# Will this change to a Trainium2 kernel pass its check?

The kernel runs 3 model parts in a row (siglip, confl, internlm) on the 8 cores of one Trainium2 chip. It is written with Tile and Bass and kept as a source tree under src/, which a build step joins into one file. The check builds it, runs it in the instruction-level simulator with the race detector on, and compares the outputs with a reference. The source before the change passes.

## The change

~~~diff
--- a/src/common/norm.py
+++ b/src/common/norm.py
@@ -1,11 +1,11 @@
 from concourse import mybir
-from src.common.order import aps, banks, sems, table
+from src.common.order import aps, banks, busy, sems, table
 OP, AF = mybir.AluOpType, mybir.ActivationFunctionType
 def over(row, K, W):
     return row.unsqueeze(1).to_broadcast([128, K, W])
 def spread(cols, W):
     return cols.unsqueeze(2).to_broadcast([128, cols.shape[1], W])
-def ln_columns(e, name, x, xm, K, W, gain, bias, eps, outs, t, bank, used, after):
+def ln_columns(e, x, xm, K, W, gain, bias, eps, outs, t, bank, used, after, spare=None):
     nc, c, A = e.nc, e.c, e.A
     pe, dv, ac = sems(e, "pe", "dv", "ac")
     D, cut = K * 128, K // 2
@@ -24,10 +24,14 @@
         (ac, 3 + on_act[0]): aps(*used["out"][0]), (ac, na - 1): aps(t.cen, t.cb, c.rs, *used["out"][1], *used["cols"]),
         (ac, na): aps(c.scrap),
     }
+    if spare is not None:
+        done[(pe, 3)] = banks(e, spare)
     with e.tc.tile_critical(done=done):
         for k in range(K):
             op = nc.tensor.matmul(mean, lhsT=c.ones_b[:], rhs=xm[:, k, :], start=k == 0, stop=k == K - 1)
         op.then_inc(pe, 1)
+        if spare is not None:
+            busy(e, spare, 4)
         nc.vector.wait_ge(pe, 1)
         for i, (a, b) in enumerate(half):
             nc.vector.scalar_tensor_tensor(cen[:, a:b, :], over(mean, b - a, W), -1.0 / D, x[:, a:b, :], op0=OP.mult, op1=OP.add).then_inc(dv, 1)
@@ -37,6 +41,8 @@
             for k in range(a, b):
                 op = nc.tensor.matmul(var, lhsT=c.ones_b[:], rhs=sq[:, k, :], start=k == 0, stop=k == K - 1)
         op.then_inc(pe, 1)
+        if spare is not None:
+            busy(e, spare, 8).then_inc(pe, 1)
         nc.scalar.wait_ge(pe, 2)
         nc.scalar.activation(rs, var, AF.Sqrt, bias=c.eps[:, eps : eps + 1], scale=1.0 / D).then_inc(ac, 1)
         nc.vector.wait_ge(ac, 3)
--- a/src/common/order.py
+++ b/src/common/order.py
@@ -12,12 +12,15 @@
     return [e.sem[n] for n in names]
 def table(e, func):
     return e.nc.scalar.activation(e.c.scrap[:, 1:2], e.c.scrap[:, 0:1], func)
+def busy(e, bank, n):
+    ones = e.c.ones_b
+    for _ in range(n):
+        op = e.nc.tensor.matmul(e.A.f32(bank, 512), lhsT=ones[:], rhs=ones[:, 0:1].to_broadcast([128, 512]), start=True, stop=True)
+    return op
 def keep_warm(e, bank, n):
-    pe, ones = e.sem["pe"], e.c.ones_b
-    with e.tc.tile_critical(done={(pe, 1): [ones[:], *banks(e, bank)]}):
-        for _ in range(n):
-            op = e.nc.tensor.matmul(e.A.f32(bank, 512), lhsT=ones[:], rhs=ones[:, 0:1].to_broadcast([128, 512]), start=True, stop=True)
-        op.then_inc(pe, 1)
+    pe = e.sem["pe"]
+    with e.tc.tile_critical(done={(pe, 1): [e.c.ones_b[:], *banks(e, bank)]}):
+        busy(e, bank, n).then_inc(pe, 1)
 def aps(*tensors):
     return [t[:] for t in tensors]
 def banks(e, *numbers):
--- a/src/common/proj.py
+++ b/src/common/proj.py
@@ -1,7 +1,7 @@
 from concourse import mybir
 from src.common.order import aps, banks, sems, table
 OP, AF = mybir.AluOpType, mybir.ActivationFunctionType
-def project(e, name, K, W, w, xb, out, copy, bank, used, recv=None, bias=None, src=None):
+def project(e, K, W, w, xb, out, copy, bank, used, recv=None, bias=None, src=None):
     nc, c, A = e.nc, e.c, e.A
     pe, dv, ac = sems(e, "pe", "dv", "ac")
     cut = K // 2
@@ -41,7 +41,7 @@
         for k in range(n):
             nc.tensor.transpose(ps[:, k, :], src[:, (k0 + k) * 128 : (k0 + k + 1) * 128], c.ident_b[0:W, 0:W])
         nc.vector.tensor_tensor(out[:, k0 : k0 + n, :], ps, bias[:, k0 : k0 + n].unsqueeze(2).to_broadcast([128, n, W]), OP.add)
-def back(e, name, src, K, W, out, bank, used):
+def back(e, src, K, W, out, bank, used):
     nc, c, A = e.nc, e.c, e.A
     pe, ac = sems(e, "pe", "ac")
     groups = [(k, min(8, K - k)) for k in range(0, K, 8)]
--- a/src/confl/conv.py
+++ b/src/confl/conv.py
@@ -10,10 +10,10 @@
 def gate(e):
     nc, s, A = e.nc, e.cf, e.A
     used = {"x": [s.xa, s.xaw], "out": [[s.hw0], [s.hw1]], "cols": [s.cols]}
-    norm.ln_columns(e, "cf_c_ln", s.xa, s.xaw, K, WW, vec(s, "g_c"), vec(s, "b_c"), 1, [s.hw0, s.hw1], Wide(s), [4, 5], used, AF.Sigmoid)
+    norm.ln_columns(e, s.xa, s.xaw, K, WW, vec(s, "g_c"), vec(s, "b_c"), 1, [s.hw0, s.hw1], Wide(s), [4, 5], used, AF.Sigmoid, spare=6)
     pe, dv, ac = sems(e, "pe", "dv", "ac")
     done = {
-        (pe, 4): aps(s.pw1, s.hw0, s.hw1, s.rows2, e.c.ident_b) + banks(e, 0, 1, 2, 3), (ac, 2): aps(s.sig) + banks(e, 0, 2),
+        (pe, 4): aps(s.pw1a, s.pw1b, s.hw0, s.hw1, s.rows2, e.c.ident_b) + banks(e, 0, 1, 2, 3), (ac, 2): aps(s.sig) + banks(e, 0, 2),
         (dv, 4): aps(s.sig, s.u, e.c.edge) + banks(e, 1, 3),
     }
     with e.tc.tile_critical(done=done):
@@ -24,7 +24,7 @@
                     m = 8 * i + 4 * g + j
                     for k in range(K):
                         h = (s.hw0, s.hw1)[k // 4][:, k % 4, :]
-                        nc.tensor.matmul(ps[:, j, :], lhsT=s.pw1[:, k, m * 128 : (m + 1) * 128], rhs=h, start=k == 0, stop=False)
+                        nc.tensor.matmul(ps[:, j, :], lhsT=(s.pw1a, s.pw1b)[k // 4][:, k % 4, m * 128 : (m + 1) * 128], rhs=h, start=k == 0, stop=False)
                     pick = e.c.ident_b[0:16, m : m + 1].to_broadcast([16, WW])
                     op = nc.tensor.matmul(ps[:, j, :], lhsT=s.rows2[0:16, :], rhs=pick, start=False, stop=True)
                 op.then_inc(pe, 1)
@@ -58,9 +58,9 @@
     nc, s = e.nc, e.cf
     nc.gpsimd.tensor_tensor(s.xb[:], s.xa[:, :, PAD : PAD + W], norm.spread(vec(s, "b_pw2"), W), OP.add)
     used = {"x": [s.cv, s.xm], "out": [[s.hn0], [s.hn1]], "cols": [s.cols]}
-    norm.ln_columns(e, "cf_dw_ln", s.cv, s.xm, K, W, vec(s, "g_dw"), vec(s, "b_dw"), 1, [s.hn0, s.hn1], s, [4, 5], used, AF.Silu)
+    norm.ln_columns(e, s.cv, s.xm, K, W, vec(s, "g_dw"), vec(s, "b_dw"), 1, [s.hn0, s.hn1], s, [4, 5], used, AF.Silu, spare=6)
     for i, hn in enumerate((s.hn0, s.hn1)):
         nc.scalar.activation(s.us[:, 4 * i : 4 * i + 4, :], hn[:], AF.Silu)
     used = {"src": [s.us], "x": [s.xb], "cols": [], "out": [s.xf], "copy": [s.xm]}
-    proj.project(e, "cf_pw2", K, W, s.pw2, s.xb, s.xf, s.xm, [2, 3], used, src=s.us)
+    proj.project(e, K, W, s.pw2, s.xb, s.xf, s.xm, [2, 3], used, src=s.us)
 
--- a/src/confl/load.py
+++ b/src/confl/load.py
@@ -49,9 +49,11 @@
     e.stream.load(s.wqkv, [(s.wqkv[:, :, j * 128 : (j + 1) * 128], blocks(i["confl_w_" + n])) for j, n in enumerate("qkv")])
 def weights_out(e):
     e.stream.whole((e.cf.wo, blocks(e.ins["confl_w_o"])))
-def weights_conv(e):
-    s, i = e.cf, e.ins
-    e.stream.whole((s.pw1, blocks(i["confl_w_pw1"])), (s.pw2, blocks(i["confl_w_pw2"])))
+def weights_pw1(e, half):
+    w = (e.cf.pw1a, e.cf.pw1b)[half]
+    e.stream.whole((w, blocks(e.ins["confl_w_pw1"])[:, 4 * half : 4 * half + 4, :]))
+def weights_pw2(e):
+    e.stream.whole((e.cf.pw2, blocks(e.ins["confl_w_pw2"])))
 def weights_ffn2(e):
     s, i = e.cf, e.ins
     e.stream.whole((s.f2up, blocks(i["confl_w_f2up"])), (s.f2down, blocks(i["confl_w_f2down"])))
--- a/src/confl/out.py
+++ b/src/confl/out.py
@@ -4,11 +4,12 @@
 from src.confl.ffn import vec
 AF = mybir.ActivationFunctionType
 def output(e):
-    nc, s = e.nc, e.cf
+    s = e.cf
     used = {"x": [s.xf, s.xm], "out": [[s.yT], [s.yT]], "cols": [s.cols]}
     outs = [s.yT[:, 0:4, :], s.yT[:, 4:8, :]]
-    norm.ln_columns(e, "cf_out_ln", s.xf, s.xm, K, W, vec(s, "g_out"), vec(s, "b_out"), 1, outs, s, [1, 2], used, AF.Exp)
-    proj.back(e, "cf_back", s.yT, K, W, s.yn, [5], {"src": s.yT, "out": s.yn})
+    norm.ln_columns(e, s.xf, s.xm, K, W, vec(s, "g_out"), vec(s, "b_out"), 1, outs, s, [1, 2], used, AF.Exp)
+    proj.back(e, s.yT, K, W, s.yn, [5], {"src": s.yT, "out": s.yn})
     e.X.gather(s.yall[:], s.yn[:])
-    nc.sync.dma_start(out=e.outs[1].rearrange("(r p) f -> p r f", p=64), in_=s.yall[:])
+def store(e):
+    e.nc.sync.dma_start(out=e.outs[1].rearrange("(r p) f -> p r f", p=64), in_=e.cf.yall[:])
 
--- a/src/confl/plan.py
+++ b/src/confl/plan.py
@@ -16,7 +16,8 @@
     "f1down": (W_B + 8192, [128, 4, 1024], BF),
     "wqkv": (W_C, [128, K, 384], BF),
     "wo": (W_C + 6144, [128, K, 1024], BF),
-    "pw1": (W_A + 16384, [128, K, 2048], BF),
+    "pw1a": (W_A + 16384, [128, 4, 2048], BF),
+    "pw1b": (W_A + 32768, [128, 4, 2048], BF),
     "pw2": (W_B, [128, K, 1024], BF),
     "f2up": (W_C, [128, K, 512], BF),
     "f2down": (W_C + 8192, [128, 4, 1024], BF),
@@ -31,7 +32,7 @@
     "hall1": (ACT + 13312, [128, 8, 4 * W], BF),
     **{f"hid{m}": (ACT + 22528 + 1024 * m, [128, 512], BF) for m in range(4)},
     "rall": (ACT + 18432, [128, 8, W], F32),
-    "xm": (ACT + 50432, [128, K, W], BF),
+    "xm": (ACT + 50464 - 32, [128, K, W], BF),
     "cb": (ACT + 51456, [128, K, W], BF),
     **{f"send{i}": (ACT + 27648 + 3072 * i, [128, 8, 192 if i < 2 else 128], BF) for i in range(3)},
     **{f"recv{i}": (ACT + 36864 + 3072 * i, [128, 8, 192 if i < 2 else 128], BF) for i in range(3)},
@@ -61,8 +62,8 @@
     "cbw": (ACT + 23776, [128, K, WW], BF),
     "hw0": (ACT + 25024, [128, 4, WW], BF),
     "hw1": (ACT + 25664, [128, 4, WW], BF),
-    "yT": (ACT + 47264, [128, K, W], BF),
-    "yn": (ACT + 48384, [64, 1024], BF),
+    "yT": (ACT + 31744, [128, K, W], BF),
+    "yn": (ACT + 48416, [64, 1024], BF),
     "yall": (MID, [64, 8, 1024], BF),
 }
 
--- a/src/confl/proj.py
+++ b/src/confl/proj.py
@@ -16,5 +16,5 @@
     s = e.cf
     used = {"src": [s.mixr, s.mixT], "x": [s.xw], "cols": [s.cols2], "out": [s.xa], "copy": [s.xaw]}
     bv = s.cols2[:, COL2["b_v"] : COL2["b_v"] + 8]
-    proj.project(e, "cf_proj", K, WW, s.wo, s.xw, s.xa, s.xaw, [0, 1, 2, 3], used, recv=s.mixr[:].rearrange("p r f -> p (r f)"), bias=bv, src=s.mixT)
+    proj.project(e, K, WW, s.wo, s.xw, s.xa, s.xaw, [0, 1, 2, 3], used, recv=s.mixr[:].rearrange("p r f -> p (r f)"), bias=bv, src=s.mixT)
 
--- a/src/internlm/load.py
+++ b/src/internlm/load.py
@@ -1,15 +1,19 @@
-from src.common import consts
 from src.common.stream import blocks
-def rows(e):
-    s, i = e.il, e.ins
-    e.stream.rows(s.rows, [(i["internlm_g_a"][:], 16, 128)])
-def vectors(e):
-    consts.columns(e, 6, e.il.cols, e.il.rows, 16)
+def gains(e):
+    s = e.il
+    e.stream.load(s.g16, [(s.g16[:, 8 * h : 8 * h + 8], e.ins["internlm_g_a"][1024 * h : 1024 * h + 1024].rearrange("(p j) -> p j", j=8)) for h in range(2)])
+    e.nc.gpsimd.tensor_copy(s.cols[:], s.g16[:])
 def angles(e):
     s = e.il
     e.stream.whole(*[(t, e.ins["internlm_" + n][:, :].to_broadcast([128, 64])) for n, t in (("cos", s.cos), ("sin", s.sin))])
-def weights(e):
+def weights_qkv(e):
     s, i = e.il, e.ins
-    e.stream.load(s.wqkv, [(s.wqkv[:, :, a : a + w], blocks(i["internlm_w_" + n])) for n, a, w in (("q", 0, 256), ("k", 256, 128), ("v", 384, 128))])
-    e.stream.whole((s.wo, blocks(i["internlm_w_o"])))
+    parts = []
+    for n, a, w in (("q", 0, 256), ("k", 256, 128), ("v", 384, 128)):
+        for half in range(2):
+            src = i["internlm_w_" + n][1024 * half : 1024 * half + 1024, :].rearrange("(p j) f -> p j f", j=8)
+            parts.append((s.wqkv[:, 8 * half : 8 * half + 8, a : a + w], src))
+    e.stream.load(s.wqkv, parts)
+def weights_out(e):
+    e.stream.whole((e.il.wo, blocks(e.ins["internlm_w_o"])))
 
--- a/src/internlm/plan.py
+++ b/src/internlm/plan.py
@@ -1,7 +1,7 @@
 from src.common.arena import ACT, BF, CONST, F32, KT, MID, W_A, W_C
 W_B_FREE = MID + 16384
 PLAN = {
-    "rows": (MID + 11520, [128, 128], BF),
+    "g16": (W_A + 49408, [128, 16], BF),
     "cols": (CONST + 5952, [128, 16], F32),
     "cos": (W_A + 49152, [128, 64], BF),
     "sin": (W_A + 49280, [128, 64], BF),
--- a/src/internlm/qkv.py
+++ b/src/internlm/qkv.py
@@ -15,6 +15,7 @@
     nc, s, A, y1 = e.nc, e.il, e.A, e.cf.yall
     pe, dv, ac, po = sems(e, "pe", "dv", "ac", "po")
     ssq = s.small[0:64, 0:2]
+    xn = s.xn[:].rearrange("p r (f j) -> p r f j", j=8)
     done = {
         (ac, 2): aps(y1), (ac, 3): aps(s.hT1, *s.stats) + banks(e, 1), (dv, 3): aps(y1, *s.stats), (dv, 4): aps(s.hT0) + banks(e, 0),
         (po, 1): aps(e.c.mhalf, *s.stats), (pe, 2): aps(s.xn, e.c.ident_b) + banks(e, 0, 1),
@@ -34,7 +35,7 @@
             for r in range(2):
                 nc.tensor.wait_ge(dv, 2 + r)
                 for k in range(4):
-                    op = nc.tensor.transpose(ps[:, k, r, :], s.xn[:, r, (4 * i + k) * 128 : (4 * i + k + 1) * 128], e.c.ident_b[0:64, 0:64])
+                    op = nc.tensor.transpose(ps[:, k, r, :], xn[:, r, :, 4 * i + k], e.c.ident_b[0:64, 0:64])
             op.then_inc(pe, 1)
         nc.vector.wait_ge(pe, 1)
         nc.vector.tensor_copy(s.hT0[:], A.bf(0, 4, 128)).then_inc(dv, 1)
--- a/src/schedule.py
+++ b/src/schedule.py
@@ -9,72 +9,78 @@
     sg_load.vectors(e)
     sg_load.weights(e)
     cf_load.rows(e)
-    il_load.rows(e)
     consts.edges(e)
     cf_load.weights_ffn1(e)
     sg_qkv.qkv(e)
     sg_attn.attention(e)
     sg_proj.residual_in(e)
     sg_ffn.prepare(e)
-    keep_warm(e, 6, 6)
+    keep_warm(e, 6, 3)
     sg_proj.project(e)
     cf_load.vectors(e)
-    il_load.vectors(e)
     cf_load.rotary(e)
     cf_ffn.prepare(e, "f1", e.cf.f1up, 6)
     e.stream.after(e.sg.hall1)
     cf_load.weights_qkv(e)
     cache.load_values(e, range(0, 2))
-    keep_warm(e, 7, 6)
     sg_ffn.up(e)
     cf_load.diagonals(e, range(0, 4))
     sg_ffn.down(e)
     cf_qkv.prepare(e)
-    keep_warm(e, 6, 6)
     sg_ffn.total(e)
 def confl(e):
     cf_ffn.norm_first(e)
-    sg_ffn.output(e)
-    keep_warm(e, 7, 12)
-    il_load.angles(e)
+    keep_warm(e, 7, 6)
+    e.stream.after(e.cf.hall1)
+    cf_load.weights_out(e)
+    cf_load.weights_pw1(e, 0)
     cf_ffn.first(e)
     cf_load.diagonals(e, range(4, 8))
-    keep_warm(e, 6, 10)
+    keep_warm(e, 6, 8)
     cf_ffn.total(e)
     cf_qkv.halo(e)
     cf_qkv.normed(e)
-    keep_warm(e, 7, 12)
+    keep_warm(e, 7, 8)
     e.stream.after(e.cf.hall1)
-    cf_load.weights_out(e)
-    cf_load.weights_conv(e)
+    cf_load.weights_pw1(e, 1)
+    cf_load.weights_pw2(e)
+    cache.load_keys(e, range(0, 8))
     cf_qkv.qkv(e)
     cf_attn.attention(e)
     cf_proj.window(e)
-    keep_warm(e, 7, 8)
+    keep_warm(e, 7, 6)
     cf_proj.project(e)
     e.stream.after(e.cf.mixr)
     cf_load.weights_ffn2(e)
-    cache.load_keys(e, range(0, 16))
+    cache.load_keys(e, range(8, 16))
     conv.gate(e)
     cache.load_values(e, range(2, 4))
+    il_load.gains(e)
+    il_load.angles(e)
+    il_load.weights_qkv(e)
     cf_ffn.prepare(e, "f2", e.cf.f2up, 0)
     conv.taps(e)
     conv.finish(e)
     e.pid_dve = e.nc.vector.partition_id()
     cf_ffn.norm_second(e)
-    cache.turn_keys(e, range(0, 6))
-    e.stream.after(e.cf.hall1)
-    il_load.weights(e)
+    cache.turn_keys(e, range(0, 3))
     cf_ffn.second(e)
-    cache.turn_keys(e, range(6, 9))
+    cache.turn_keys(e, range(3, 7))
+    il_qkv.merge(e, range(0, 4))
     cf_ffn.total(e)
-    il_qkv.merge(e, range(0, 8))
+    il_load.weights_out(e)
     cf_out.output(e)
-    cache.turn_keys(e, range(9, 16))
+    sg_ffn.turned(e)
+    cache.turn_keys(e, range(7, 13))
+    il_qkv.merge(e, range(4, 8))
 def internlm(e):
     il_qkv.norm(e)
+    sg_ffn.gather(e)
     il_qkv.residual(e)
+    cf_out.store(e)
+    sg_ffn.store(e)
     il_qkv.qkv(e)
+    cache.turn_keys(e, range(13, 16))
     il_attn.scores(e)
     il_attn.mix(e)
     il_out.output(e)
--- a/src/siglip/ffn.py
+++ b/src/siglip/ffn.py
@@ -19,9 +19,11 @@
 def total(e):
     s = e.sg
     f.total(e, [s.recv0, s.recv1, s.recv2], 1.0, s.xb, [s.yT], [s.xb])
-def output(e):
-    nc, s = e.nc, e.sg
-    proj.back(e, "sg_out", s.yT, K, W, s.yn, [5, 6], {"src": s.yT, "out": s.yn})
-    e.X.gather(s.yall[:], s.yn[:])
-    nc.sync.dma_start(out=e.outs[0].rearrange("(r p) f -> p r f", p=64), in_=s.yall[:])
+def turned(e):
+    s = e.sg
+    proj.back(e, s.yT, K, W, s.yn, [5, 6], {"src": s.yT, "out": s.yn})
+def gather(e):
+    e.X.gather(e.sg.yall[:], e.sg.yn[:])
+def store(e):
+    e.nc.sync.dma_start(out=e.outs[0].rearrange("(r p) f -> p r f", p=64), in_=e.sg.yall[:])
 
--- a/src/siglip/plan.py
+++ b/src/siglip/plan.py
@@ -1,4 +1,4 @@
-from src.common.arena import ACT, BF, CONST, F32, KT, MID, W_A
+from src.common.arena import ACT, BF, CONST, F32, MID, W_A, W_B
 from src.siglip.config import K, W
 PLAN = {
     "rows": (MID + 8192, [128, 128], BF),
@@ -33,7 +33,7 @@
     **{f"send{i}": (ACT + 27648 + 3072 * i, [128, 8, 192], BF) for i in range(3)},
     **{f"recv{i}": (ACT + 36864 + 3072 * i, [128, 8, 192], BF) for i in range(3)},
     "yT": (ACT + 47264, [128, K, W], BF),
-    "yn": (ACT + 48416, [64, 1152], BF),
-    "yall": (KT, [64, 8, 1152], BF),
+    "yn": (W_B, [64, 1152], BF),
+    "yall": (ACT + 27648, [64, 8, 1152], BF),
 }
 
--- a/src/siglip/proj.py
+++ b/src/siglip/proj.py
@@ -8,7 +8,7 @@
     nc, s = e.nc, e.sg
     recv = s.mixr[:].rearrange("p r f -> p (r f)")
     used = {"src": [s.mixr, s.mixT], "x": [s.xb], "cols": [s.cols], "out": [s.x1], "copy": [s.xm]}
-    proj.project(e, "sg_proj", K, W, s.wo, s.xb, s.x1, s.xm, [0, 1, 2, 3, 4], used, recv=recv, bias=s.cols[:, 54:63], src=s.mixT)
+    proj.project(e, K, W, s.wo, s.xb, s.x1, s.xm, [0, 1, 2, 3, 4], used, recv=recv, bias=s.cols[:, 54:63], src=s.mixT)
     norm.center(e, s.x1, s.xm, K, W, 0, [s.h0, s.h1], s.sq, [6, 7], {"x": [s.x1, s.xm], "sq": s.sq}, AF.Gelu_apprx_tanh)
     for h, every in ((s.h0, s.hall0), (s.h1, s.hall1)):
         e.X.gather(every[:], h[:].rearrange("p k t -> p (k t)"))
~~~

## Review

The diff moves siglip yn to W_B, siglip yall to ACT + 27648, and confl yT to ACT + 31744, and it splits pw1 in two. In src/confl/plan.py, which offsets and shapes do the confl tiles have before the change, and which of them overlap ACT + 31744, ACT + 48416, W_A + 16384 or ACT + 27648?

~~~text
$ cat -n src/confl/plan.py | sed -n '1,67p'
1	from src.common.arena import ACT, BF, CONST, F32, MID, W_A, W_B, W_C
2	from src.confl.config import K, W, WW
3	PLAN = {
4	    "rows": (MID + 8448, [128, 128], BF),
5	    "rows2": (W_C + 22528, [128, 128], BF),
6	    "rows3": (MID + 8704, [128, 128], BF),
7	    "cst": (MID + 8960, [128, 2, 4, 32], BF),
8	    "rep": (MID + 9472, [128, 2, 4, 128], BF),
9	    "cols": (CONST + 2432, [128, 128], F32),
10	    "cols2": (CONST + 2944, [128, 36], F32),
11	    "b16": (CONST + 5664, [128, 128], BF),
12	    "taps": (CONST + 3104, [128, 120], F32),
13	    "cos": (CONST + 3584, [128, 512], BF),
14	    "sin": (CONST + 4608, [128, 512], BF),
15	    "f1up": (W_B, [128, K, 512], BF),
16	    "f1down": (W_B + 8192, [128, 4, 1024], BF),
17	    "wqkv": (W_C, [128, K, 384], BF),
18	    "wo": (W_C + 6144, [128, K, 1024], BF),
19	    "pw1": (W_A + 16384, [128, K, 2048], BF),
20	    "pw2": (W_B, [128, K, 1024], BF),
21	    "f2up": (W_C, [128, K, 512], BF),
22	    "f2down": (W_C + 8192, [128, 4, 1024], BF),
23	    **{f"diag{k}": (MID + 3840 * k, [128, 15, 128], BF) for k in range(8)},
24	    "xf": (ACT, [128, K, W], F32),
25	    "xb": (ACT + 2048, [128, K, W], F32),
26	    "cen": (ACT + 4096, [128, K, WW], F32),
27	    "sq": (ACT + 6592, [128, K, WW], BF),
28	    "h0": (ACT + 7840, [128, 4, W], BF),
29	    "h1": (ACT + 8352, [128, 4, W], BF),
30	    "hall0": (ACT + 9216, [128, 8, 4 * W], BF),
31	    "hall1": (ACT + 13312, [128, 8, 4 * W], BF),
32	    **{f"hid{m}": (ACT + 22528 + 1024 * m, [128, 512], BF) for m in range(4)},
33	    "rall": (ACT + 18432, [128, 8, W], F32),
34	    "xm": (ACT + 50432, [128, K, W], BF),
35	    "cb": (ACT + 51456, [128, K, W], BF),
36	    **{f"send{i}": (ACT + 27648 + 3072 * i, [128, 8, 192 if i < 2 else 128], BF) for i in range(3)},
37	    **{f"recv{i}": (ACT + 36864 + 3072 * i, [128, 8, 192 if i < 2 else 128], BF) for i in range(3)},
38	    "hs": (ACT + 17408, [128, K, 14], F32),
39	    "halo": (ACT + 22528, [128, 10, K, 14], F32),
40	    "qraw": (ACT + 27648, [128, 2, 512], BF),
41	    "qk": (ACT + 29696, [128, 2, 512], BF),
42	    "t1": (ACT + 31744, [128, 2, 512], BF),
43	    "t2": (ACT + 36864, [128, 2, 512], BF),
44	    "v": (ACT + 40960, [128, 4, 2, 65], BF),
45	    "P": (ACT + 17856, [128, 3, 512], BF),
46	    "small": (ACT + 20928, [128, 64], F32),
47	    "PT": (ACT + 31744, [128, 2, 4, 526], BF),
48	    "mixs": (ACT + 42016, [78, 8, 128], BF),
49	    "vT": (ACT + 44064, [128, 512], BF),
50	    "mixr": (ACT + 45088, [78, 8, 128], BF),
51	    "mixT": (ACT + 21184, [128, K, WW], BF),
52	    "xw": (ACT + 31744, [128, K, WW], F32),
53	    "xa": (ACT + 34240, [128, K, WW], F32),
54	    "sig": (ACT + 36736, [128, K, WW], F32),
55	    "u": (ACT + 39232, [128, K, WW], BF),
56	    "cv": (ACT + 27648, [128, K, W], F32),
57	    "hn0": (ACT + 29696, [128, 4, W], BF),
58	    "hn1": (ACT + 30208, [128, 4, W], BF),
59	    "us": (ACT + 40480, [128, K, W], BF),
60	    "xaw": (ACT + 22528, [128, K, WW], BF),
61	    "cbw": (ACT + 23776, [128, K, WW], BF),
62	    "hw0": (ACT + 25024, [128, 4, WW], BF),
63	    "hw1": (ACT + 25664, [128, 4, WW], BF),
64	    "yT": (ACT + 47264, [128, K, W], BF),
65	    "yn": (ACT + 48384, [64, 1024], BF),
66	    "yall": (MID, [64, 8, 1024], BF),
67	}
~~~

Confl yn would end at ACT + 50464, past xm at ACT + 50432. In src/internlm/plan.py, which tiles lie on W_A + 49408, W_B, KT and the ACT bytes of the siglip outputs?

~~~text
$ cat -n src/internlm/plan.py | sed -n '1,33p'
1	from src.common.arena import ACT, BF, CONST, F32, KT, MID, W_A, W_C
2	W_B_FREE = MID + 16384
3	PLAN = {
4	    "rows": (MID + 11520, [128, 128], BF),
5	    "cols": (CONST + 5952, [128, 16], F32),
6	    "cos": (W_A + 49152, [128, 64], BF),
7	    "sin": (W_A + 49280, [128, 64], BF),
8	    "wqkv": (W_A + 32768, [128, 16, 512], BF),
9	    "wo": (W_C + 16384, [128, 16, 256], BF),
10	    **{f"KT{c}": (KT + 2048 * c, [128, 8, 128], BF) for c in range(16)},
11	    **{f"V{c}": (W_A + 8192 * c, [128, 32, 128], BF) for c in range(4)},
12	    "xn": (ACT, [64, 2, 1024], BF),
13	    "small": (ACT + 4096, [128, 128], F32),
14	    "hT0": (ACT + 4608, [128, 4, 128], BF),
15	    "hT1": (ACT + 5632, [128, 4, 128], BF),
16	    "qr": (ACT + 8704, [128, 3, 128], F32),
17	    "t1": (ACT + 10240, [128, 3, 128], F32),
18	    "t2": (ACT + 11776, [128, 3, 128], F32),
19	    "vb": (ACT + 13824, [128, 128], BF),
20	    "qT": (ACT + 14080, [128, 2, 128], BF),
21	    "st": (ACT + 14592, [128, 2, 128], F32),
22	    "pf": (ACT + 15616, [128, 2, 128], F32),
23	    "pb": (ACT + 16640, [128, 2, 128], BF),
24	    "PT": (ACT + 17152, [128, 2, 128], BF),
25	    "pdiag": (ACT + 17664, [128, 2, 128], BF),
26	    "mixT": (ACT + 18176, [128, 256], BF),
27	    "mall": (ACT + 18688, [128, 8, 256], BF),
28	    "xres": (ACT + 22784, [128, 1024], BF),
29	    "y2": (ACT + 24832, [128, 256], BF),
30	    "yall": (ACT + 25344, [128, 8, 256], BF),
31	    **{f"w{k}": (W_B_FREE + 1024 * k, [128, 512], BF) for k in range(8)},
32	    "tmp": (W_B_FREE + 8192, [128, 2, 512], F32),
33	}
~~~

The confl plan shows which tiles share bytes by offset. In src/main.py, how are the plans placed, and which semaphores does the collective receive?

~~~text
$ cat -n src/main.py | sed -n '1,36p'
1	from src.common import consts
2	from src.common.arena import Arena
3	from src.common.exchange import Exchange
4	from src.common.order import allocate
5	from src.common.stream import Stream
6	from src.confl.config import SHARDS as CF_SHARDS
7	from src.confl.plan import PLAN as CF_PLAN
8	from src.internlm.config import SHARDS as IL_SHARDS
9	from src.internlm.plan import PLAN as IL_PLAN
10	from src.schedule import run
11	from src.siglip.config import SHARDS as SG_SHARDS
12	from src.siglip.plan import PLAN as SG_PLAN
13	ALL = ("core_a", "core_b", "hbm")
14	class Env:
15	    pass
16	def input_shard_spec():
17	    return {k: tuple(ALL if d else None for d in dims) for k, dims in {**SG_SHARDS, **CF_SHARDS, **IL_SHARDS}.items()}
18	def tile_stack_siglip_confl_internlm_kernel(tc, ins, outs):
19	    nc = tc.nc
20	    e = Env()
21	    e.tc, e.nc, e.ins, e.outs = tc, nc, ins, outs
22	    e.A = Arena(nc)
23	    e.c, e.sg, e.cf = e.A.place_all(consts.PLAN), e.A.place_all(SG_PLAN, "sg_"), e.A.place_all(CF_PLAN, "cf_")
24	    e.il = e.A.place_all(IL_PLAN, "il_")
25	    arrivals = [getattr(s, n) for s in (e.sg, e.cf) for n in ("mixr", "hall0", "hall1", "rall", "recv0", "recv1", "recv2", "yall")] + [e.cf.halo, e.il.mall, e.il.yall]
26	    e.il.KT, e.il.V = [getattr(e.il, f"KT{c}") for c in range(16)], [getattr(e.il, f"V{c}") for c in range(4)]
27	    e.il.w = [getattr(e.il, f"w{k}") for k in range(8)]
28	    e.il.stats = [e.il.small]
29	    e.cf.diag = [getattr(e.cf, f"diag{k}") for k in range(8)]
30	    allocate(e)
31	    e.stream = Stream(e)
32	    with tc.manual_schedule():
33	        consts.build(e)
34	        with tc.collective(replica_groups=[list(range(8))], shared_outs=[t[:] for t in arrivals], sems=29) as cc:
35	            e.X = Exchange(cc)
36	            run(e)
~~~

The diff adds a third tensor increment to ln_columns under the name spare. In src/common/norm.py, which increments and waits on pe, dv and ac does the block hold, and which uses of banks does done state?

~~~text
$ cat -n src/common/norm.py | sed -n '1,80p'
1	from concourse import mybir
2	from src.common.order import aps, banks, sems, table
3	OP, AF = mybir.AluOpType, mybir.ActivationFunctionType
4	def over(row, K, W):
5	    return row.unsqueeze(1).to_broadcast([128, K, W])
6	def spread(cols, W):
7	    return cols.unsqueeze(2).to_broadcast([128, cols.shape[1], W])
8	def ln_columns(e, name, x, xm, K, W, gain, bias, eps, outs, t, bank, used, after):
9	    nc, c, A = e.nc, e.c, e.A
10	    pe, dv, ac = sems(e, "pe", "dv", "ac")
11	    D, cut = K * 128, K // 2
12	    half = ((0, cut), (cut, K))
13	    cen, cb, sq, rs = t.cen[:, 0:K, 0:W], t.cb[:, 0:K, 0:W], t.sq[:, 0:K, 0:W], c.rs[:, 0:W]
14	    mean, var = A.f32(bank[0], W), A.f32(bank[1], W)
15	    on_dve = [2, (K - cut + 1) // 2]
16	    on_act = [cut - 2, K - cut - on_dve[1]]
17	    nd, na = 5 + sum(on_dve), 4 + sum(on_act)
18	    done = {
19	        (pe, 1): aps(c.ones_b, *used["x"]) + banks(e, bank[0]),
20	        (pe, 2): aps(t.sq, c.ones_b) + banks(e, bank[1]),
21	        (dv, 2): aps(*used["x"]) + banks(e, bank[0]),
22	        (dv, 4 + on_dve[0]): aps(*used["out"][0]), (dv, nd): aps(t.cen, t.cb, c.rs, *used["out"][1], *used["cols"]),
23	        (ac, 3): aps(t.sq, c.eps) + banks(e, bank[1]),
24	        (ac, 3 + on_act[0]): aps(*used["out"][0]), (ac, na - 1): aps(t.cen, t.cb, c.rs, *used["out"][1], *used["cols"]),
25	        (ac, na): aps(c.scrap),
26	    }
27	    with e.tc.tile_critical(done=done):
28	        for k in range(K):
29	            op = nc.tensor.matmul(mean, lhsT=c.ones_b[:], rhs=xm[:, k, :], start=k == 0, stop=k == K - 1)
30	        op.then_inc(pe, 1)
31	        nc.vector.wait_ge(pe, 1)
32	        for i, (a, b) in enumerate(half):
33	            nc.vector.scalar_tensor_tensor(cen[:, a:b, :], over(mean, b - a, W), -1.0 / D, x[:, a:b, :], op0=OP.mult, op1=OP.add).then_inc(dv, 1)
34	            nc.scalar.wait_ge(dv, i + 1)
35	            nc.scalar.activation(sq[:, a:b, :], cen[:, a:b, :], AF.Square).then_inc(ac, 1)
36	            nc.tensor.wait_ge(ac, i + 1)
37	            for k in range(a, b):
38	                op = nc.tensor.matmul(var, lhsT=c.ones_b[:], rhs=sq[:, k, :], start=k == 0, stop=k == K - 1)
39	        op.then_inc(pe, 1)
40	        nc.scalar.wait_ge(pe, 2)
41	        nc.scalar.activation(rs, var, AF.Sqrt, bias=c.eps[:, eps : eps + 1], scale=1.0 / D).then_inc(ac, 1)
42	        nc.vector.wait_ge(ac, 3)
43	        nc.vector.reciprocal(rs, rs).then_inc(dv, 1)
44	        n, m = 3, 3
45	        for i, (a, b) in enumerate(half):
46	            nc.vector.wait_ge(dv, 3)
47	            nc.vector.tensor_tensor(cb[:, a:b, :], cen[:, a:b, :], over(rs, b - a, W), OP.mult).then_inc(dv, 1)
48	            n += 1
49	            nc.vector.wait_ge(dv, n)
50	            nc.scalar.wait_ge(dv, n)
51	            for k in range(a, b):
52	                o, g, bb = outs[i][:, k - a, :], gain[:, k : k + 1], bias[:, k : k + 1]
53	                if k - a < on_dve[i]:
54	                    nc.vector.tensor_scalar(o, cb[:, k, :], g, bb, op0=OP.mult, op1=OP.add).then_inc(dv, 1)
55	                else:
56	                    nc.scalar.activation(o, cb[:, k, :], AF.Identity, bias=bb, scale=g).then_inc(ac, 1)
57	            n += on_dve[i]
58	        table(e, after).then_inc(ac, 1)
59	def center(e, x, xm, K, W, eps, outs, sq, bank, used, after):
60	    nc, c, A = e.nc, e.c, e.A
61	    pe, dv, ac = sems(e, "pe", "dv", "ac")
62	    D, cut = K * 128, K // 2
63	    mean, var = A.f32(bank[0], W), A.f32(bank[1], W)
64	    done = {
65	        (pe, 1): aps(c.ones_b, *used["x"]) + banks(e, bank[0]), (pe, 2): aps(used["sq"], c.ones_b) + banks(e, bank[1]),
66	        (dv, 1): aps(outs[0]), (dv, 2): aps(outs[1], *used["x"]) + banks(e, bank[0]), (dv, 3): aps(c.rs),
67	        (ac, 3): aps(used["sq"], c.eps, c.rs, *outs) + banks(e, bank[1]), (ac, 4): aps(c.scrap),
68	    }
69	    with e.tc.tile_critical(done=done):
70	        for k in range(K):
71	            op = nc.tensor.matmul(mean, lhsT=c.ones_b[:], rhs=xm[:, k, :], start=k == 0, stop=k == K - 1)
72	        op.then_inc(pe, 1)
73	        nc.vector.wait_ge(pe, 1)
74	        for i, (a, b) in enumerate(((0, cut), (cut, K))):
75	            nc.vector.scalar_tensor_tensor(outs[i][:], over(mean, b - a, W), -1.0 / D, x[:, a:b, :], op0=OP.mult, op1=OP.add).then_inc(dv, 1)
76	            nc.scalar.wait_ge(dv, i + 1)
77	            nc.scalar.activation(sq[:, a:b, :], outs[i][:], AF.Square).then_inc(ac, 1)
78	            nc.tensor.wait_ge(ac, i + 1)
79	            for k in range(a, b):
80	                op = nc.tensor.matmul(var, lhsT=c.ones_b[:], rhs=sq[:, k, :], start=k == 0, stop=k == K - 1)
~~~

The diff changes the order in which weights are loaded by e.stream. In src/schedule.py, what is the old order and what surrounds the moved lines?

~~~text
$ cat -n src/schedule.py | sed -n '1,80p'
1	from src.common import consts
2	from src.common.order import keep_warm
3	from src.confl import attn as cf_attn, conv, ffn as cf_ffn, load as cf_load, out as cf_out, proj as cf_proj, qkv as cf_qkv
4	from src.internlm import attn as il_attn, cache, load as il_load, out as il_out, qkv as il_qkv
5	from src.siglip import attn as sg_attn, ffn as sg_ffn, load as sg_load, norm_in, proj as sg_proj, qkv as sg_qkv
6	def siglip(e):
7	    sg_load.first(e)
8	    norm_in.norm_in(e)
9	    sg_load.vectors(e)
10	    sg_load.weights(e)
11	    cf_load.rows(e)
12	    il_load.rows(e)
13	    consts.edges(e)
14	    cf_load.weights_ffn1(e)
15	    sg_qkv.qkv(e)
16	    sg_attn.attention(e)
17	    sg_proj.residual_in(e)
18	    sg_ffn.prepare(e)
19	    keep_warm(e, 6, 6)
20	    sg_proj.project(e)
21	    cf_load.vectors(e)
22	    il_load.vectors(e)
23	    cf_load.rotary(e)
24	    cf_ffn.prepare(e, "f1", e.cf.f1up, 6)
25	    e.stream.after(e.sg.hall1)
26	    cf_load.weights_qkv(e)
27	    cache.load_values(e, range(0, 2))
28	    keep_warm(e, 7, 6)
29	    sg_ffn.up(e)
30	    cf_load.diagonals(e, range(0, 4))
31	    sg_ffn.down(e)
32	    cf_qkv.prepare(e)
33	    keep_warm(e, 6, 6)
34	    sg_ffn.total(e)
35	def confl(e):
36	    cf_ffn.norm_first(e)
37	    sg_ffn.output(e)
38	    keep_warm(e, 7, 12)
39	    il_load.angles(e)
40	    cf_ffn.first(e)
41	    cf_load.diagonals(e, range(4, 8))
42	    keep_warm(e, 6, 10)
43	    cf_ffn.total(e)
44	    cf_qkv.halo(e)
45	    cf_qkv.normed(e)
46	    keep_warm(e, 7, 12)
47	    e.stream.after(e.cf.hall1)
48	    cf_load.weights_out(e)
49	    cf_load.weights_conv(e)
50	    cf_qkv.qkv(e)
51	    cf_attn.attention(e)
52	    cf_proj.window(e)
53	    keep_warm(e, 7, 8)
54	    cf_proj.project(e)
55	    e.stream.after(e.cf.mixr)
56	    cf_load.weights_ffn2(e)
57	    cache.load_keys(e, range(0, 16))
58	    conv.gate(e)
59	    cache.load_values(e, range(2, 4))
60	    cf_ffn.prepare(e, "f2", e.cf.f2up, 0)
61	    conv.taps(e)
62	    conv.finish(e)
63	    e.pid_dve = e.nc.vector.partition_id()
64	    cf_ffn.norm_second(e)
65	    cache.turn_keys(e, range(0, 6))
66	    e.stream.after(e.cf.hall1)
67	    il_load.weights(e)
68	    cf_ffn.second(e)
69	    cache.turn_keys(e, range(6, 9))
70	    cf_ffn.total(e)
71	    il_qkv.merge(e, range(0, 8))
72	    cf_out.output(e)
73	    cache.turn_keys(e, range(9, 16))
74	def internlm(e):
75	    il_qkv.norm(e)
76	    il_qkv.residual(e)
77	    il_qkv.qkv(e)
78	    il_attn.scores(e)
79	    il_attn.mix(e)
80	    il_out.output(e)
~~~

main.py line 34 opens the collective with shared_outs of the arrival tiles and sems=29. In src/common/exchange.py, what do gather and the other exchanges issue?

~~~text
$ cat -n src/common/exchange.py | sed -n '1,16p'
1	class Exchange:
2	    def __init__(self, cc):
3	        self.cc, self.used = cc, 0
4	    def _sem(self):
5	        self.used += 1
6	        return self.cc.sems[self.used - 1]
7	    def gather(self, every, mine):
8	        sem = self._sem()
9	        inc = self.cc.remote_dma_broadcast_einops(every, mine, remote_sem=sem, repeat="R p f -> S p R f")
10	        self.cc.wait_inc(sem, inc, acquire=[every])
11	    def scatter(self, recv, send):
12	        sem = self._sem()
13	        inc = self.cc.remote_dma_broadcast_einops(
14	            recv.rearrange("p r f -> p (r f)"), send.rearrange("p s f -> p (s f)"), remote_sem=sem, rearrange="R p (S f) -> S p (R f)", sizes={"S": 8}
15	        )
16	        self.cc.wait_inc(sem, inc, acquire=[recv])
~~~

main.py line 25 shows all three yall tiles among the shared arrivals. In src/internlm/qkv.py, how do merge, norm, residual and qkv read the gathered confl rows, the column permutation, the banks and the ACT tiles?

~~~text
$ cat -n src/internlm/qkv.py | sed -n '1,79p'
1	from concourse import mybir
2	from src.common.order import aps, banks, sems
3	from src.internlm.config import EPS
4	OP, AF = mybir.AluOpType, mybir.ActivationFunctionType
5	def merge(e, blocks):
6	    nc, s, (dv,) = e.nc, e.il, sems(e, "dv")
7	    n = len(blocks)
8	    with e.tc.tile_critical(done={(dv, 2 * n): aps(s.wqkv, s.cols, s.tmp, *[s.w[k] for k in blocks])}):
9	        for i, k in enumerate(blocks):
10	            tmp = s.tmp[:, i % 2, :]
11	            nc.vector.tensor_scalar(tmp, s.wqkv[:, 8 + k, :], s.cols[:, 8 + k : 9 + k], None, op0=OP.mult).then_inc(dv, 1)
12	            nc.vector.wait_ge(dv, 2 * i + 1)
13	            nc.vector.scalar_tensor_tensor(s.w[k][:], s.wqkv[:, k, :], s.cols[:, k : k + 1], tmp, op0=OP.mult, op1=OP.add).then_inc(dv, 1)
14	def norm(e):
15	    nc, s, A, y1 = e.nc, e.il, e.A, e.cf.yall
16	    pe, dv, ac, po = sems(e, "pe", "dv", "ac", "po")
17	    ssq = s.small[0:64, 0:2]
18	    done = {
19	        (ac, 2): aps(y1), (ac, 3): aps(s.hT1, *s.stats) + banks(e, 1), (dv, 3): aps(y1, *s.stats), (dv, 4): aps(s.hT0) + banks(e, 0),
20	        (po, 1): aps(e.c.mhalf, *s.stats), (pe, 2): aps(s.xn, e.c.ident_b) + banks(e, 0, 1),
21	    }
22	    with e.tc.tile_critical(done=done):
23	        for r in range(2):
24	            nc.scalar.activation(s.xn[:, r, :], y1[:, 6 + r, :], AF.Square, accum_out=ssq[:, r : r + 1]).then_inc(ac, 1)
25	        nc.vector.wait_ge(ac, 2)
26	        nc.vector.tensor_scalar(ssq, ssq, 1.0 / 1024, EPS, op0=OP.mult, op1=OP.add).then_inc(dv, 1)
27	        nc.gpsimd.wait_ge(dv, 1)
28	        nc.gpsimd.tensor_tensor(ssq, ssq, e.c.mhalf[0:64, 0:2], OP.pow).then_inc(po, 1)
29	        nc.vector.wait_ge(po, 1)
30	        for r in range(2):
31	            nc.vector.tensor_scalar(s.xn[:, r, :], y1[:, 6 + r, :], ssq[:, r : r + 1], None, op0=OP.mult).then_inc(dv, 1)
32	        for i, hT in enumerate((s.hT0, s.hT1)):
33	            ps = A.bf(i, 4, 2, 64)
34	            for r in range(2):
35	                nc.tensor.wait_ge(dv, 2 + r)
36	                for k in range(4):
37	                    op = nc.tensor.transpose(ps[:, k, r, :], s.xn[:, r, (4 * i + k) * 128 : (4 * i + k + 1) * 128], e.c.ident_b[0:64, 0:64])
38	            op.then_inc(pe, 1)
39	        nc.vector.wait_ge(pe, 1)
40	        nc.vector.tensor_copy(s.hT0[:], A.bf(0, 4, 128)).then_inc(dv, 1)
41	        nc.scalar.wait_ge(pe, 2)
42	        nc.scalar.copy(s.hT1[:], A.bf(1, 4, 128)).then_inc(ac, 1)
43	def residual(e):
44	    s = e.il
45	    for r in range(2):
46	        e.nc.sync.dma_start(out=s.xres[64 * r : 64 * r + 64, :], in_=e.cf.yall[:, 6 + r, :])
47	def qkv(e):
48	    nc, s, A = e.nc, e.il, e.A
49	    pe, dv, ac = sems(e, "pe", "dv", "ac")
50	    new = s.small[:, 8:10]
51	    done = {
52	        (pe, 3): aps(s.hT0, s.hT1, *s.w, s.qr, e.c.ident_f) + banks(e, 2, 3, 4), (ac, 1): aps(s.vb) + banks(e, 3),
53	        (dv, 5): aps(s.qT, s.t2, s.cos, s.sin) + banks(e, 2, 4), (dv, 7): aps(s.qr, s.t1, *s.stats),
54	    }
55	    with e.tc.tile_critical(done=done):
56	        for bank, a, b in ((2, 0, 384), (3, 384, 512)):
57	            for k in range(8):
58	                hT = (s.hT0, s.hT1)[k // 4][:, k % 4, :]
59	                op = nc.tensor.matmul(A.f32(bank, b - a), lhsT=hT, rhs=s.w[k][:, a:b], start=k == 0, stop=k == 7)
60	            op.then_inc(pe, 1)
61	        nc.scalar.wait_ge(pe, 2)
62	        nc.scalar.copy(s.vb[:], A.f32(3, 128)).then_inc(ac, 1)
63	        raw = A.f32(2, 3, 2, 64)
64	        t1, t2, qr = (x[:].rearrange("p n (c f) -> p n c f", c=2) for x in (s.t1, s.t2, s.qr))
65	        nc.vector.wait_ge(pe, 1)
66	        for t, tab in ((t1, s.cos), (t2, s.sin)):
67	            nc.vector.tensor_tensor(t, raw, tab[:].unsqueeze(1).unsqueeze(1).to_broadcast([128, 3, 2, 64]), OP.mult).then_inc(dv, 1)
68	        nc.vector.wait_ge(dv, 2)
69	        nc.vector.tensor_tensor(qr[:, :, 0, :], t1[:, :, 0, :], t2[:, :, 1, :], OP.subtract).then_inc(dv, 1)
70	        nc.vector.tensor_tensor(qr[:, :, 1, :], t1[:, :, 1, :], t2[:, :, 0, :], OP.add).then_inc(dv, 1)
71	        nc.tensor.wait_ge(dv, 4)
72	        for g in range(2):
73	            op = nc.tensor.transpose(A.f32(4, 2, 128)[:, g, :], s.qr[:, g, :], e.c.ident_f[:])
74	        op.then_inc(pe, 1)
75	        nc.vector.wait_ge(pe, 3)
76	        nc.vector.tensor_copy(s.qT[:], A.f32(4, 2, 128)).then_inc(dv, 1)
77	        nc.vector.tensor_tensor(s.t1[:, 0:2, :], s.qr[:, 0:2, :], s.qr[:, 2:3, :].to_broadcast([128, 2, 128]), OP.mult).then_inc(dv, 1)
78	        nc.vector.wait_ge(dv, 6)
79	        nc.vector.tensor_reduce(new, s.t1[:, 0:2, :], axis=mybir.AxisListType.X, op=OP.add).then_inc(dv, 1)
~~~

il yall at ACT + 25344 ends at ACT + 29440 and the moved siglip yall starts at ACT + 27648. Where in lib/concourse are tile_critical, the collective, wait_inc, keepalive_nop and the remote broadcast defined?

~~~text
$ grep -rnE 'def (tile_critical|collective|wait_inc|keepalive_nop|remote_dma_broadcast_einops|manual_schedule|alloc_semaphore|lower_ap)|shared_outs' lib/concourse
(library or docs, not printed)
~~~

The grep pointed to lib/concourse/tile.py for the collective, with wait_inc at line 727. What do lines 685 to 764 say of the entry and of wait_inc?

~~~text
$ cat -n lib/concourse/tile.py | sed -n '685,764p'
(library or docs, not printed)
~~~

The same grep pointed to lib/concourse/tile.py line 952 for the broadcast that gather and scatter use. Which engine issues it?

~~~text
$ cat -n lib/concourse/tile.py | sed -n '950,1029p'
(library or docs, not printed)
~~~

The broadcast is issued through nc.gpsimd with a token, exact_deps False by default, and wait_inc as exchange.py calls it, on the block's own semaphores and without block_collective, executes nothing itself. The siglip yall at ACT + 27648 ends at ACT + 46080 and il yall at ACT + 25344 ends at ACT + 29440. In src/internlm/attn.py, which exchange comes before the last gather, and which engine and tiles lead to it?

~~~text
$ cat -n src/internlm/attn.py | sed -n '1,69p'
1	from concourse import mybir
2	from src.common.order import aps, banks, sems
3	from src.internlm.cache import RUN
4	from src.internlm.config import B, SCALE
5	OP, AF, AX = mybir.AluOpType, mybir.ActivationFunctionType, mybir.AxisListType
6	def scores(e):
7	    nc, s, A = e.nc, e.il, e.A
8	    pe, dv, ac = sems(e, "pe", "dv", "ac")
9	    new, mx, nm, total, d = (s.small[:, a : a + 2] for a in (8, 10, 12, 14, 16))
10	    ps, turned = A.f32(5, 2, B), A.f32(6, 2, B)
11	    done = {
12	        (pe, 2): aps(*s.KT, s.qT, s.st, e.c.ident_f) + banks(e, 5, 6), (ac, 3): aps(s.pf, *s.stats) + banks(e, 6),
13	        (dv, 12): aps(s.st, s.pf, s.pb, s.pdiag, e.c.ident_f, *s.stats) + banks(e, 5, 6),
14	    }
15	    with e.tc.tile_critical(done=done):
16	        for b in range(B):
17	            op = nc.tensor.matmul(ps[:, :, b], lhsT=s.KT[b // 8][:, b % 8, :], rhs=s.qT[:, :, b], start=True, stop=True)
18	        op.then_inc(pe, 1)
19	        nc.vector.wait_ge(pe, 1)
20	        nc.vector.tensor_copy(s.st[:], ps).then_inc(dv, 1)
21	        nc.tensor.wait_ge(dv, 1)
22	        for g in range(2):
23	            op = nc.tensor.transpose(turned[:, g, :], s.st[:, g, :], e.c.ident_f[:])
24	        op.then_inc(pe, 1)
25	        nc.vector.wait_ge(pe, 2)
26	        nc.vector.tensor_reduce(mx, turned, axis=AX.X, op=OP.max).then_inc(dv, 1)
27	        nc.vector.wait_ge(dv, 2)
28	        nc.vector.tensor_tensor(mx, mx, new, OP.max).then_inc(dv, 1)
29	        nc.vector.wait_ge(dv, 3)
30	        nc.vector.tensor_scalar(nm, mx, -SCALE, None, op0=OP.mult).then_inc(dv, 1)
31	        nc.vector.tensor_tensor(d, new, mx, OP.subtract).then_inc(dv, 1)
32	        nc.scalar.wait_ge(dv, 4)
33	        for g in range(2):
34	            nc.scalar.activation(s.pf[:, g, :], turned[:, g, :], AF.Exp, bias=nm[:, g : g + 1], scale=SCALE, accum_out=total[:, g : g + 1]).then_inc(ac, 1)
35	        nc.scalar.wait_ge(dv, 5)
36	        nc.scalar.activation(d, d, AF.Exp, scale=SCALE).then_inc(ac, 1)
37	        nc.vector.wait_ge(ac, 3)
38	        nc.vector.tensor_tensor(total, total, d, OP.add).then_inc(dv, 1)
39	        nc.vector.wait_ge(dv, 6)
40	        nc.vector.reciprocal(total, total).then_inc(dv, 1)
41	        nc.vector.wait_ge(dv, 7)
42	        for g in range(2):
43	            dst, src = s.pb[:, g, :].rearrange("p (a j) -> p a j", j=RUN), s.pf[:, g, :].rearrange("p (j a) -> p a j", j=RUN)
44	            nc.vector.tensor_scalar(dst, src, total[:, g : g + 1], None, op0=OP.mult).then_inc(dv, 1)
45	        nc.vector.tensor_tensor(d, d, total, OP.mult).then_inc(dv, 1)
46	        nc.vector.wait_ge(dv, 10)
47	        for g in range(2):
48	            nc.vector.tensor_scalar(s.pdiag[:, g, :], e.c.ident_f[:], d[:, g : g + 1], None, op0=OP.mult).then_inc(dv, 1)
49	def mix(e):
50	    nc, s, A = e.nc, e.il, e.A
51	    pe, dv, ac = sems(e, "pe", "dv", "ac")
52	    pt, ps = A.bf(7, 2, B), A.f32(0, 2, B)
53	    done = {
54	        (pe, 2): aps(s.pb, s.vb, s.pdiag, s.PT, *s.V, e.c.ident_b) + banks(e, 0, 7), (dv, 1): aps(s.PT) + banks(e, 7), (ac, 1): aps(s.mixT) + banks(e, 0),
55	    }
56	    with e.tc.tile_critical(done=done):
57	        for g in range(2):
58	            op = nc.tensor.transpose(pt[:, g, :], s.pb[:, g, :], e.c.ident_b[:])
59	        op.then_inc(pe, 1)
60	        nc.tensor.matmul(ps, lhsT=s.vb[:], rhs=s.pdiag[:], start=True, stop=True)
61	        nc.vector.wait_ge(pe, 1)
62	        nc.vector.tensor_copy(s.PT[:], pt).then_inc(dv, 1)
63	        nc.tensor.wait_ge(dv, 1)
64	        for b in range(B):
65	            op = nc.tensor.matmul(ps[:, :, b], lhsT=s.V[b // 32][:, b % 32, :], rhs=s.PT[:, :, b], start=False, stop=True, skip_group_check=True)
66	        op.then_inc(pe, 1)
67	        nc.scalar.wait_ge(pe, 2)
68	        nc.scalar.copy(s.mixT[:], ps.rearrange("p g b -> p (g b)")).then_inc(ac, 1)
69	    e.X.gather(s.mall[:], s.mixT[:])
~~~

The same overlap of il yall and siglip yall is open. In src/internlm/out.py, where is the last gather placed, and what does its source y2 depend on?

~~~text
$ cat -n src/internlm/out.py | sed -n '1,13p'
1	from concourse import bass, mybir
2	from src.common.order import aps, banks
3	OP = mybir.AluOpType
4	def output(e):
5	    nc, s, pe = e.nc, e.il, e.sem["pe"]
6	    ps = e.A.f32(1, 256)
7	    with e.tc.tile_critical(done={(pe, 1): aps(s.mall, s.wo) + banks(e, 1)}):
8	        for k in range(16):
9	            op = nc.tensor.matmul(ps, lhsT=s.mall[:, k // 2, (k % 2) * 128 : (k % 2) * 128 + 128], rhs=s.wo[:, k, :], start=k == 0, stop=k == 15)
10	        op.then_inc(pe, 1)
11	    nc.vector.tensor_tensor(s.y2[:], ps, s.xres[:, bass.ds((e.pid_dve % 4) * 256, 256)], OP.add)
12	    e.X.gather(s.yall[:], s.y2[:])
13	    nc.sync.dma_start(out=e.outs[2][:, :], in_=s.yall[:].rearrange("p r f -> p (r f)"))
~~~

The hazard of il yall over siglip yall at ACT + 27648 to ACT + 29440 is not closed by any line that was read. Does the check report it?

## Verdict

1. The change moves siglip yall from KT to ACT + 27648 and gathers and stores it after il_qkv.norm. il yall, ACT + 25344 plus 8*256*2 = 4096 bytes, ends at ACT + 29440, so 1792 bytes are shared. Before, siglip yall lay at KT, apart from il yall.
2. The siglip gather itself is ordered: Pool's pow in norm (internlm/qkv.py 27-28) follows ACT's Square reads of confl yall (line 24), hence every peer's yn, total and yT.
3. The gather of il yall (internlm/out.py 12) follows mall from all cores. A core's mall follows mixT (internlm/attn.py 68-69), which depends on work of the compute engines, not on the sync store of siglip yall nor on its arrivals. The wait_inc of exchange.py, on the block's own semaphores and without block_collective, executes nothing itself. A fast core can write il yall where a peer's store still reads.
4. Closed: spare adds one pe increment and lists (pe, 3), and wait 2 is met by the second in PE order; the (p j) rows match xn's f*8+j columns and the gains; siglip yT at ACT + 47264 to 48416 meets neither mixr (ends 47136) nor the new yn (48416).
5. Step 3 weighs most and likely comes out as a data race.

Forecast: data race.

## The check

~~~text
tile_stack_siglip_confl_internlm.py: 36 modules, 1507 lines
E   concourse.bass_interp.WorkerRaceCondition: Worker process crashed during simulation: 1 (exit code 1), 2 (exit code 1), 3 (exit code 1), 4 (exit code 1), 5 (exit code 1), 6 (exit code 1), 7 (exit code 1), 8 (exit code 1)
E   Worker 1 raised bass_rust.RaceCondition: Multi-core race on timed_kernel/il_yall_271: prior op issued by core 0, current op issued by core 5 (detected on core 0)
E   WRITE(timed_kernel/il_yall_271) without proper synchronization with prior op READ(timed_kernel/sg_yall_148) that updates DMAHW3_88 to 16, but this WRITE only waited on DMAHW3_88 >= 0. The prior op is SDMA packets on HWDGE queue of SP (qSPDynamicHW) engines 0,1,2,3,4,5,6,7,8,9,10,11,12,13,14,15 (#83 on engine 0).
E   Prior Instruction I-3466 :  SP DMACopy wait:S[SP_sequencer_88]>=4 out=[dt.bfloat16@out_0_set:[[1152, 64], [73728, 8], [1, 1152]]] in=[dt.bfloat16@timed_kernel/sg_yall_148_set:[[9216, 64], [1152, 8], [1, 1152]]] queue=qSPDynamicHW mode=Copy oob_is_err=True cce_op=AluOpType.bypass single_packet=False ant_dge_precooked=False  update:S[DMAHW3_88]+=16 layer=timed_kernel
E   Current Instruction I-3871 :  PL RemoteDMABroadcastHostgenTriggerAnt wait:S[DVE_88]>=7 out=[dt.bfloat16@timed_kernel/il_yall_271_set:[[2048, 128], [1, 2048]]] in=[dt.bfloat16@timed_kernel/il_y2_270_set:[[256, 128], [1, 256]]] contiguous_bytes=512 remote_sem=170 remote_sem_name=collective_27_88 local_sem_update=SyncUpdate(sync_type='semaphore', id=173, ant_name='DMAHOSTGEN0_88', update_mode='sem-add-imm', update_value=16, update_reg=None) src_stride_d=0 src_stride_i=262144 src_stride_j=0 dst_stride_s=512 dst_stride_i=262144 dst_stride_j=0 dim_i=128 dim_j=1 dst_shared=False cce=0 cce_dtype=0 replica_group_size=8 port_peer_only=False  layer=timed_kernel
E   Prior READ AP: PhysicalAccessPattern(ap=[[9216, 64], [1152, 8], [1, 1152]], offset=0, dtype=dt.bfloat16, dynamic_ap_info=None, memref='timed_kernel/sg_yall_148', memsetref='timed_kernel/sg_yall_148_set', shape_register=None, bass_ap=None)
E   Current WRITE AP: PhysicalAccessPattern(ap=[[2048, 128], [1, 256]], offset=1280, dtype=dt.bfloat16, dynamic_ap_info=None, memref='timed_kernel/il_yall_271', memsetref='timed_kernel/il_yall_271_set', shape_register=None, bass_ap=None)
E   Shadow view of prior READ:2775
E   Shadow view of current WRITE:3134
E   Prior Instruction Traceback:
E     File "test_sim_stack_siglip_confl_internlm.py", line 1161, in test_tile_stack_siglip_confl_internlm
E       _rtest()
E     File "test_sim_stack_siglip_confl_internlm.py", line 867, in test_tile_stack_siglip_confl_internlm
E       _ret = tile_stack_siglip_confl_internlm_kernel(tc, ins, outs)
E     File "src/main.py:36, in tile_stack_siglip_confl_internlm_kernel
E       schedule__run(e)
E     File "src/schedule.py:90, in schedule__run
E       schedule__internlm(e)
E     File "src/schedule.py:81, in schedule__internlm
E       siglip_ffn__store(e)
E     File "src/siglip/ffn.py:28, in siglip_ffn__store
E       e.nc.sync.dma_start(out=e.outs[0].rearrange("(r p) f -> p r f", p=64), in_=e.sg.yall[:])
E   Current Instruction Traceback:
E     File "test_sim_stack_siglip_confl_internlm.py", line 1161, in test_tile_stack_siglip_confl_internlm
E       _rtest()
E     File "test_sim_stack_siglip_confl_internlm.py", line 867, in test_tile_stack_siglip_confl_internlm
E       _ret = tile_stack_siglip_confl_internlm_kernel(tc, ins, outs)
E     File "src/main.py:36, in tile_stack_siglip_confl_internlm_kernel
E       schedule__run(e)
E     File "src/schedule.py:90, in schedule__run
E       schedule__internlm(e)
E     File "src/schedule.py:86, in schedule__internlm
E       internlm_out__output(e)
E     File "src/internlm/out.py:12, in internlm_out__output
E       e.X.gather(s.yall[:], s.y2[:])
E     File "src/common/exchange.py:9, in gather
E       inc = self.cc.remote_dma_broadcast_einops(every, mine, remote_sem=sem, repeat="R p f -> S p R f")
E     File "concourse/tile.py", line 989, in remote_dma_broadcast_einops
E     File "concourse/bass.py", line 830, in remote_dma_broadcast_einops
E   (The other workers' errors are in this exception's `raised`, and on stderr.)
1 failed
~~~

## Finding the cause

The output named the race of siglip yall's store on core 0 with il yall's gather from core 5, as step 3 of the verdict expected. Do the other workers' errors in check.log name any other tensor?

~~~text
$ grep -rnE 'Multi-core race on|Race on|without proper synchronization|SemaphoreRace|uninitialized|potentially conflicting' check.log
31:bass_rust.RaceCondition: Multi-core race on timed_kernel/il_yall_271: prior op issued by core 3, current op issued by core 5 (detected on core 3)
95:bass_rust.RaceCondition: Multi-core race on timed_kernel/il_yall_271: prior op issued by core 2, current op issued by core 5 (detected on core 2)
159:bass_rust.RaceCondition: Multi-core race on timed_kernel/il_yall_271: prior op issued by core 6, current op issued by core 5 (detected on core 6)
223:bass_rust.RaceCondition: Multi-core race on timed_kernel/il_yall_271: prior op issued by core 4, current op issued by core 5 (detected on core 4)
288:bass_rust.RaceCondition: Multi-core race on timed_kernel/il_yall_271: prior op issued by core 5, current op issued by core 6 (detected on core 5)
352:bass_rust.RaceCondition: Multi-core race on timed_kernel/il_yall_271: prior op issued by core 1, current op issued by core 5 (detected on core 1)
416:bass_rust.RaceCondition: Multi-core race on timed_kernel/il_yall_271: prior op issued by core 0, current op issued by core 5 (detected on core 0)
480:bass_rust.RaceCondition: Multi-core race on timed_kernel/il_yall_271: prior op issued by core 7, current op issued by core 5 (detected on core 7)
543:E   Worker 1 raised bass_rust.RaceCondition: Multi-core race on timed_kernel/il_yall_271: prior op issued by core 0, current op issued by core 5 (detected on core 0)
544:E   WRITE(timed_kernel/il_yall_271) without proper synchronization with prior op READ(timed_kernel/sg_yall_148) that updates DMAHW3_88 to 16, but this WRITE only waited on DMAHW3_88 >= 0. The prior op is SDMA packets on HWDGE queue of SP (qSPDynamicHW) engines 0,1,2,3,4,5,6,7,8,9,10,11,12,13,14,15 (#83 on engine 0)
~~~

For a patch that moves il yall off the shared bytes, which tiles in the whole of src/ are placed relative to W_B?

~~~text
$ grep -rnE W_B src
src/internlm/plan.py:2:W_B_FREE = MID + 16384
src/internlm/plan.py:31:    **{f"w{k}": (W_B_FREE + 1024 * k, [128, 512], BF) for k in range(8)},
src/internlm/plan.py:32:    "tmp": (W_B_FREE + 8192, [128, 2, 512], F32),
src/common/arena.py:8:W_B = 55872
src/confl/plan.py:1:from src.common.arena import ACT, BF, CONST, F32, MID, W_A, W_B, W_C
src/confl/plan.py:15:    "f1up": (W_B, [128, K, 512], BF),
src/confl/plan.py:16:    "f1down": (W_B + 8192, [128, 4, 1024], BF),
src/confl/plan.py:21:    "pw2": (W_B, [128, K, 1024], BF),
src/siglip/plan.py:1:from src.common.arena import ACT, BF, CONST, F32, MID, W_A, W_B
src/siglip/plan.py:36:    "yn": (W_B, [64, 1152], BF),
~~~

Arena line 8 gives W_B as 55872, and pw2 there takes 8*1024*2 = 16384 bytes. Which code in the whole of src/ uses pw2, f1up or f1down, the tiles that confl/plan.py places there?

~~~text
$ grep -rnE 'pw2|f1up|f1down|sg\.yn|s\.yn' src
src/schedule.py:22:    cf_ffn.prepare(e, "f1", e.cf.f1up, 6)
src/schedule.py:46:    cf_load.weights_pw2(e)
src/confl/config.py:6:    "confl_w_f1up": (None, 8), "confl_b_f1up": (8,), "confl_w_f1down": (8, None),
src/confl/config.py:10:VEC = ("g_f1", "b_f1", "b_f1down", "g_a", "b_a", "b_o", "g_c", "b_c", "g_dw", "b_dw", "b_pw2", "g_f2", "b_f2", "b_f2down", "g_out", "b_out")
src/confl/config.py:12:VEC2 = (("b_pw1", 16), ("b_v", 8), ("b_f1up", 4), ("b_f2up", 4), ("b_q", 1), ("b_k", 1))
src/confl/config.py:13:COL2 = {"b_pw1": 0, "b_v": 16, "b_f1up": 24, "b_f2up": 28, "b_q": 32, "b_k": 33, "b_vln": 34}
src/confl/plan.py:15:    "f1up": (W_B, [128, K, 512], BF),
src/confl/plan.py:16:    "f1down": (W_B + 8192, [128, 4, 1024], BF),
src/confl/plan.py:21:    "pw2": (W_B, [128, K, 1024], BF),
src/confl/conv.py:59:    nc.gpsimd.tensor_tensor(s.xb[:], s.xa[:, :, PAD : PAD + W], norm.spread(vec(s, "b_pw2"), W), OP.add)
src/confl/conv.py:65:    proj.project(e, K, W, s.pw2, s.xb, s.xf, s.xm, [2, 3], used, src=s.us)
src/confl/ffn.py:33:    up_down(e, "f1", e.cf.f1up, e.cf.f1down)
src/confl/load.py:46:    e.stream.whole((s.f1up, blocks(i["confl_w_f1up"])), (s.f1down, blocks(i["confl_w_f1down"])))
src/confl/load.py:55:def weights_pw2(e):
src/confl/load.py:56:    e.stream.whole((e.cf.pw2, blocks(e.ins["confl_w_pw2"])))
src/confl/out.py:11:    proj.back(e, s.yT, K, W, s.yn, [5], {"src": s.yT, "out": s.yn})
src/confl/out.py:12:    e.X.gather(s.yall[:], s.yn[:])
src/siglip/ffn.py:24:    proj.back(e, s.yT, K, W, s.yn, [5, 6], {"src": s.yT, "out": s.yn})
src/siglip/ffn.py:26:    e.X.gather(e.sg.yall[:], e.sg.yn[:])
~~~

All eight race reports in check.log are on il yall. The grep of W_B over src/ shows f1up, f1down, pw2 and siglip yn there, and pw2 is last read in conv.finish. Does il yall at W_B + 4096 end the race without opening another?

Worker 1 reports a peer's write into il yall without order against its own SP read of siglip yall (siglip/ffn.py 28). The change moved siglip yall from KT to ACT + 27648 (siglip/plan.py), while il yall covers ACT + 25344 to ACT + 29440, so the last 1792 bytes are shared. It also moved the gather and the store after internlm norm. The last gather (internlm/out.py 12) follows y2, and so the peers' mall rows. These follow mixT and the compute engines, never the peer's SP store. So core 5 writes il yall on core 0 while nothing orders that with core 0's store.

~~~diff
--- a/src/internlm/plan.py
+++ b/src/internlm/plan.py
@@ -1,4 +1,4 @@
-from src.common.arena import ACT, BF, CONST, F32, KT, MID, W_A, W_C
+from src.common.arena import ACT, BF, CONST, F32, KT, MID, W_A, W_B, W_C
 W_B_FREE = MID + 16384
 PLAN = {
     "g16": (W_A + 49408, [128, 16], BF),
@@ -27,7 +27,7 @@
     "mall": (ACT + 18688, [128, 8, 256], BF),
     "xres": (ACT + 22784, [128, 1024], BF),
     "y2": (ACT + 24832, [128, 256], BF),
-    "yall": (ACT + 25344, [128, 8, 256], BF),
+    "yall": (W_B + 4096, [128, 8, 256], BF),
     **{f"w{k}": (W_B_FREE + 1024 * k, [128, 512], BF) for k in range(8)},
     "tmp": (W_B_FREE + 8192, [128, 2, 512], F32),
 }
~~~

The kernel likely passes. il yall then lies at W_B + 4096 to W_B + 8192, behind siglip yn, which ends at W_B + 2304. The last users of those bytes on every core are the loads and matmuls of pw2, which come before its confl yn and so before any peer's last gather.

~~~text
tile_stack_siglip_confl_internlm.py: 36 modules, 1507 lines
Relative error of output 0 in the simulator: 3.685e-03
Relative error of output 1 in the simulator: 5.438e-03
Relative error of output 2 in the simulator: 6.715e-03
1 passed
~~~

The fix was run again with one part left out at a time (lines of the changed kernel):
- src/internlm/plan.py:1: needed; without it: E   NameError: name 'W_B' is not defined
- src/internlm/plan.py:30: needed; without it: E   concourse.bass_interp.WorkerRaceCondition: Worker process crashed during simulation: 1 (exit code 1), 2 (exit code 1), 3 (exit code 1), 4 (exit code 1), 5 (exit code 1), 6 (exit code 1), 7 (exit c

## Why

In src/siglip/plan.py the change moved siglip yall from KT to ACT + 27648, onto the last 1792 bytes of il yall (ACT + 25344 to ACT + 29440). The SP store in src/siglip/ffn.py reads siglip yall, while the gather in src/internlm/out.py writes il yall on every core; its source y2 needs the peers' mall rows, which come from mixT and do not follow that store. The check raised RaceCondition, for instance core 5's write against core 0's read. Moving il yall to W_B + 4096 passed; the runs do not isolate the part of the later siglip gather and store. In these versions, il yall's gather held where the peers' earlier uses of its bytes came before data the sender had received, and failed where a peer's store read them without that order.

Read before the verdict: src/confl/plan.py:1-67, src/internlm/plan.py:1-33, src/main.py:1-36, src/common/norm.py:1-80, src/schedule.py:1-80, src/common/exchange.py:1-16, src/internlm/qkv.py:1-79, lib/concourse/tile.py:685-764, lib/concourse/tile.py:950-1029, src/internlm/attn.py:1-69, src/internlm/out.py:1-13.
